# Will this change to a Trainium2 kernel pass its check?

The kernel runs 3 model parts in a row (pe, gru, lumina) on the 8 cores of one Trainium2 chip. It is written with Tile and Bass and kept as a source tree under src/, which a build step joins into one file. The check builds it, runs it in the instruction-level simulator with the race detector on, and compares the outputs with a reference. The source before the change passes.

## The change

~~~diff
--- a/src/common/banks.py
+++ b/src/common/banks.py
@@ -27,6 +27,7 @@
     ("late", (1, 3), "gru", "gru_out", ("gate_rx", "gate_z", "shift", "angles")),
     ("norm_x", (0, 2), "gru_out", "l_in", ()),
     ("rows1_late", (5,), "gru_out", "l_in", ()),
+    ("warm_in", (3,), "l_in", "l_in", ()),
     ("pack", (0, 1, 2), "l_qkv", "l_qkv", ()),
     ("mean", (3, 4, 5), "l_qkv", "l_qkv", ()),
     ("l_v", (6, 7), "l_qkv", "l_qkv", ()),
--- a/src/lumina/enter.py
+++ b/src/lumina/enter.py
@@ -38,11 +38,15 @@
     k.pool.after(k.pe, k.down_done)
     angles = rope.Tables(sb.l_angx, BANK_ANGLES)
     return angles.spread(k, [(sb.l_angn[:, i], out[:, :].rearrange("p (c s b) -> p s c b", s=2, b=16)) for i, out in enumerate((sb.l_cosT, sb.l_sinT))])
+def blank_rows(k):
+    k.pool.after(k.pool, k.pool.n)
+    k.pool.mark(k.nc.gpsimd.memset(k.sb.l_mix[64:128, 1], 0.0))
 def blank(k):
     nc, sb = k.nc, k.sb
     k.pool.after(k.pe, k.down_done)
     k.pool.after(k.pool, k.pool.n)
     nc.gpsimd.memset(sb.l_qa[64:128, :, :], 0.0)
     k.pool.chain(nc.gpsimd.memset(sb.l_ka[64:128, :, :], 1.0))
-    return k.pool.mark(nc.gpsimd.memset(sb.l_va[:, :, :, :], 1.0))
+    k.pool.chain(nc.gpsimd.memset(sb.l_va[:, :, :, :], 1.0))
+    return k.pool.mark(nc.gpsimd.memset(sb.l_w_o[64:128, 1], 0.0))
 
--- a/src/lumina/output.py
+++ b/src/lumina/output.py
@@ -17,7 +17,7 @@
         if m >= 4:
             k.pe.after(*spreads[m - 4])
         nc.tensor.matmul(ps, lhsT=sb.l_w_o[:, 0, cols], rhs=sb.l_mix[:, 0], start=True, stop=False)
-        mark = k.pe.mark(nc.tensor.matmul(ps, lhsT=sb.l_w_o[0:64, 1, cols], rhs=sb.l_mix[0:64, 1], start=False, stop=True))
+        mark = k.pe.mark(nc.tensor.matmul(ps, lhsT=sb.l_w_o[:, 1, cols], rhs=sb.l_mix[:, 1], start=False, stop=True))
         spreads.append(reduce.spread(k, m, ps, mark))
         if m % reduce.HALF == reduce.HALF - 1:
             reduce.send(k, "att", spreads, "nall")
--- a/src/lumina/plan.py
+++ b/src/lumina/plan.py
@@ -53,7 +53,7 @@
     ("l_lnr", V0 + 38400, (P, 2, 256), F32, "l_att", "l_att"),
     ("l_rl", V0 + 40448, (P, 2, 256), F32, "l_att", "l_att"),
     ("l_m2", V0 + 42496, (P, 6), BF, "l_att", "l_att"),
-    ("l_mix", V0 + 42528, (P, 2, 256), BF, "l_att", "l_wo"),
+    ("l_mix", V0 + 42528, (P, 2, 256), BF, "l_in", "l_wo"),
     ("l_send", V0 + 43552, (P, 8, 12, 32), BF, "l_wo", "l_down"),
     ("l_x2", V0 + 18432, (P, 12, 32), F32, "l_wo", "l_down"),
     ("l_x2b", V0 + 19968, (P, 12, 32), BF, "l_wo", "l_wo"),
@@ -67,7 +67,7 @@
     ("l_y", V0 + 29696, (P, 12, 32), BF, "l_down", "end"),
     ("l_yn", V0 + 30464, (32, 1536), BF, "l_down", "end"),
 )
-AFTER_TRUNK = ("l_recv", "l_h2all", "l_PT", "l_lnr", "l_rl", "l_m2", "l_mix", "l_send", "l_x2", "l_x2b", "l_c", "l_sq2", "l_rstd", "l_h2", "l_hid", "l_sg", "l_c2", "l_y", "l_yn", "g_yT")
+AFTER_TRUNK = ("l_recv", "l_h2all", "l_PT", "l_lnr", "l_rl", "l_m2", "l_send", "l_x2", "l_x2b", "l_c", "l_sq2", "l_rstd", "l_h2", "l_hid", "l_sg", "l_c2", "l_y", "l_yn", "g_yT")
 def trunk_use(rows):
     return [row[0] for row in rows if row[0] not in AFTER_TRUNK]
 HEADS_USE = ("k_mats", "k_minus", "pe_y0", "g_hT", "g_w_o", "g_b_o", "g_yT", "l_qa", "l_ka", "l_va", "l_m2", "l_PT", "l_lnr", "l_rl", "l_mix", "l_w_o", "l_send", "l_recv")
--- a/src/schedule.py
+++ b/src/schedule.py
@@ -32,6 +32,8 @@
         project.seed(k, folded, (0,))
         k.pe.after(k.act, narrow)
         project.seed(k, folded, (1,))
+        warm(k, banks.of("warm_in"), 5)
+        enter.blank_rows(k)
         k.x.arrived(k.pool, "nall")
         y0.send(k, 0, 128, sb.pe_y0n[:, 0], (k.act, wide))
         y0.send(k, 128, 32, sb.pe_y0n[0:32, 1], (k.act, narrow))
~~~

## Review

The diff gives l_mix an earlier start, from l_att to l_in, writes l_w_o rows 64 to 127 in blank, and calls warm with bank 3. Which lines of src/ name l_mix, l_w_o, warm or blank, and so who writes, reads and places them?

~~~text
$ grep -rnE 'l_mix|l_w_o|warm|blank|AFTER_TRUNK|trunk_use|HEADS_USE' src
src/pe/first.py:8:def blank(k):
src/pe/first.py:46:            p.blank = blank(k)
src/pe/norm.py:2:from src.common.warm import warm
src/pe/norm.py:33:    warm(k, spare, idle)
src/pe/layer.py:3:from src.common.warm import warm
src/pe/layer.py:41:    warm(k, attention.BANKS_SCORE[1], 12)
src/pe/layer.py:52:            warm(k, banks.of("warm_wo"), 4)
src/pe/layer.py:55:            warm(k, banks.of("warm_wo"), 4)
src/pe/attention.py:70:    k.pe.after(k.pool, p.blank)
src/gru/layer.py:3:from src.common.warm import warm
src/gru/layer.py:18:        self.k, self.g, self.small, self.blank = k, steps.Steps(), small, state.blank(k)
src/gru/layer.py:21:            state.first(self.k, self.g, self.small, self.blank)
src/gru/layer.py:27:        warm(k, banks.of("warm_gru"), 2)
src/gru/state.py:24:def first(k, g, small, blank):
src/gru/state.py:28:    k.act.after(k.pool, blank)
src/gru/state.py:29:    k.dve.after(k.pool, blank)
src/gru/state.py:31:def blank(k):
src/schedule.py:5:from src.common.warm import warm
src/schedule.py:19:    with passage(k, "trunk", plan.trunk_use(sb.rows), (), (y0, y1)):
src/schedule.py:22:        ones, folded, y0_rows = enter.blank(k), fold.Fold(k), mlp.RowsOf(k, y)
src/schedule.py:41:    with passage(k, "heads", plan.HEADS_USE):
src/schedule.py:52:        warm(k, banks.of("warm_wo2"), 12)
src/common/warm.py:1:def warm(k, bank, count):
src/common/banks.py:16:    ("warm_wo", (6,), "wo", "wo", ()),
src/common/banks.py:24:    ("warm_gru", (7,), "gru", "gru", ()),
src/common/banks.py:25:    ("shift", (7, 3), "gru", "gru", ("gate_z", "warm_gru")),
src/common/banks.py:37:    ("warm_att", (7,), "l_att", "l_att", ("l_row",)),
src/common/banks.py:38:    ("early", (7,), "l_att", "l_att", ("l_row", "warm_att")),
src/common/banks.py:43:    ("warm_wo2", (5,), "l_wo", "l_wo", ()),
src/lumina/output.py:3:from src.common.warm import warm
src/lumina/output.py:6:BANKS, BANKS_SUM, BANKS_NORM, BANK_SPARE = (banks.of(n) for n in ("part", "sum", "l_norm", "warm_wo2"))
src/lumina/output.py:13:        k.stream.wait(k.pe, f"l_w_o{i}")
src/lumina/output.py:19:        nc.tensor.matmul(ps, lhsT=sb.l_w_o[:, 0, cols], rhs=sb.l_mix[:, 0], start=True, stop=False)
src/lumina/output.py:20:        mark = k.pe.mark(nc.tensor.matmul(ps, lhsT=sb.l_w_o[0:64, 1, cols], rhs=sb.l_mix[0:64, 1], start=False, stop=True))
src/lumina/output.py:27:    warm(k, BANK_SPARE, 3)
src/lumina/output.py:41:        consts.eps(k, EPS), BANKS_NORM, sb.l_h2[:, :, :], sb.l_g2[:, :], mod.vector(k, SHIFT_M, 0, KC), lambda i: warm(k, BANK_SPARE, (4, 8)[i]), gather,
src/lumina/plan.py:8:    ("l_w_o", W0 + 13824, (P, 2, 1536), BF, "down", "l_wo"),
src/lumina/plan.py:56:    ("l_mix", V0 + 42528, (P, 2, 256), BF, "l_att", "l_wo"),
src/lumina/plan.py:70:AFTER_TRUNK = ("l_recv", "l_h2all", "l_PT", "l_lnr", "l_rl", "l_m2", "l_mix", "l_send", "l_x2", "l_x2b", "l_c", "l_sq2", "l_rstd", "l_h2", "l_hid", "l_sg", "l_c2", "l_y", "l_yn", "g_yT")
src/lumina/plan.py:71:def trunk_use(rows):
(48 lines in all)
~~~

It showed l_w_o placed at W0 + 13824 from down to l_wo, awaited as streams l_w_o{i} in output.py line 13, and l_mix at V0 + 42528. Hazards so far: other tiles at V0 + 42528 during l_in, a stream load of l_w_o against the memset, bank 3. In which order does src/schedule.py, a hunk of the diff, issue them?

~~~text
$ cat -n src/schedule.py | sed -n '1,66p'
1	from concourse import mybir
2	from src.common import banks, tables
3	from src.common.results import Rows
4	from src.common.sections import passage
5	from src.common.warm import warm
6	from src.gru import layer as gru
7	from src.gru.output import rows as rows_of
8	from src.lumina import enter, fold, plan, project
9	from src.lumina import layer as lumina
10	from src.lumina import mlp as mlp_of_lumina
11	from src.pe import layer as pe
12	from src.pe import mlp
13	def run(k):
14	    with k.tc.manual_schedule(engines={mybir.EngineType.SP}):
15	        stages(k)
16	def stages(k):
17	    sb = k.sb
18	    y0, y1, y2 = Rows(k, "y0", 160, 1024), Rows(k, "y1", 96, 768), Rows(k, "y2", 32, 1536)
19	    with passage(k, "trunk", plan.trunk_use(sb.rows), (), (y0, y1)):
20	        y, entry, angles = pe.run(k)
21	        angles.spread(k)
22	        ones, folded, y0_rows = enter.blank(k), fold.Fold(k), mlp.RowsOf(k, y)
23	        g, late = gru.run(k, entry, lambda: lumina.prefetch_late(k), folded, angles.make)
24	        x, free = enter.norm_and_send(k, g, late, lambda: y0_rows.turn(range(4)))
25	        folded.scale()
26	        folded.weights()
27	        last = rows_of(k, sb.l_xT[:, :, :], (k.dve, x), banks.of("rows1_late"), sb.g_y1[:, 1], k.act)
28	        y0_rows.turn(range(4, 8))
29	        wide, narrow = y0_rows.copy()
30	        for line, mark in free:
31	            k.pe.after(line, mark)
32	        project.seed(k, folded, (0,))
33	        k.pe.after(k.act, narrow)
34	        project.seed(k, folded, (1,))
35	        k.x.arrived(k.pool, "nall")
36	        y0.send(k, 0, 128, sb.pe_y0n[:, 0], (k.act, wide))
37	        y0.send(k, 128, 32, sb.pe_y0n[0:32, 1], (k.act, narrow))
38	        y1.send(k, 64, 32, sb.g_y1[0:32, 1], (k.act, last))
39	        turns, v = project.run(k, folded, angles.mark, ones)
40	    early = gru.Early(k, g)
41	    with passage(k, "heads", plan.HEADS_USE):
42	        lumina.weigh_heads(k, turns, v, early)
43	    def send_early():
44	        mark = early.rows()
45	        k.x.arrived(k.pool, "att1")
46	        y1.send(k, 0, 64, sb.g_y1[0:64, 0], mark)
47	    with passage(k, "middle", plan.MIDDLE_USE, (y0, y1)):
48	        x2 = lumina.middle(k, x, send_early)
49	        for out in (y0, y1):
50	            out.arrived(k, k.sp)
51	        k.x.arrived(k.sp, "h2b")
52	        warm(k, banks.of("warm_wo2"), 12)
53	        tables.use(k, tables.SILU)
54	    y0.store(k, k.outs[0], 10)
55	    y1.store(k, k.outs[1], 6)
56	    with passage(k, "tail", plan.TAIL_USE, (y2,)):
57	        mlp_of_lumina.run(k, x2, lambda cols, ready: y2.send(k, 0, 32, sb.l_yn[:, cols], ready, cols=cols))
58	        k.x.departed(k.pool, k.x.sent)
59	        y2.arrived(k, k.sp)
60	    y2.store(k, k.outs[2], 2)
~~~

It showed blank issued at line 22 and the new calls landing between lines 34 and 35, inside the trunk passage that closes before heads. HEADS_USE and trunk_use then both list l_mix. Which other tiles does src/lumina/plan.py place on l_mix's and l_w_o's bytes, and which stages does each live in?

~~~text
$ cat -n src/lumina/plan.py | sed -n '1,80p'
1	from src.common.names import BF, F32, P
2	from src.pe.plan import A0, W_DN
3	W0 = 68608
4	V0 = 4096
5	L0, L1 = A0, A0 + 29184 + 18048
6	ROWS = (
7	    ("l_w_qkv", W0, (P, 12, 576), BF, "down", "l_qkv"),
8	    ("l_w_o", W0 + 13824, (P, 2, 1536), BF, "down", "l_wo"),
9	    ("l_w_mod0", A0 + 29184, (P, 12, 640), BF, "wo", "wo"),
10	    ("l_w_mod3", A0 + 44544, (P, 12, 128), BF, "wo", "wo"),
11	    ("l_w_mod1", 4096, (P, 12, 256), BF, "att", "wo"),
12	    ("l_w_mod2", A0 + 20736, (P, 12, 128), BF, "wo", "wo"),
13	    ("l_w_gate", W0 + 47616, (P, 12, 512), BF, "gru", "l_ff"),
14	    ("l_w_up", W0 + 59904, (P, 12, 512), BF, "gru", "l_ff"),
15	    ("l_w_down", W0 + 72192, (P, 4, 1536), BF, "gru", "l_down"),
16	    ("l_silu", 3264, (P, 12), BF, "start", "wo"),
17	    ("l_modown", 3296, (P, 9), F32, "start", "gru"),
18	    ("l_mod", 3360, (P, 8, 9), F32, "start", "end"),
19	    ("l_g1", 3648, (P, 12), F32, "start", "end"),
20	    ("l_g2", 3712, (P, 12), F32, "start", "end"),
21	    ("l_th", 3776, (P, 12), F32, "start", "gru"),
22	    ("l_c0", 3872, (P, 12), F32, "start", "gru"),
23	    ("l_nT", L0 + 1536, (P, 6, 32), BF, "l_in", "l_in"),
24	    ("l_cx", L0 + 1920, (P, 6, 32), F32, "l_in", "l_in"),
25	    ("l_sqx", L0 + 2688, (P, 6, 32), BF, "l_in", "l_in"),
26	    ("l_rx", L0 + 3072, (P, 2, 32), F32, "l_in", "l_in"),
27	    ("l_nall", L0 + 7680, (P, 8, 6, 32), BF, "up", "l_qkv"),
28	    ("l_sh", 3936, (P, 12), BF, "start", "end"),
29	    ("l_brow", W0 + 22272, (P, 576), BF, "gru", "l_qkv"),
30	    ("l_f0", L0 + 5120, (P, 576), F32, "gru", "l_in"),
31	    ("l_f1", L0 + 10752, (P, 576), F32, "gru", "l_in"),
32	    ("l_f2", L0 + 13056, (P, 576), F32, "gru", "l_in"),
33	    ("l_f3", L0 + 15360, (P, 576), F32, "gru", "l_in"),
34	    ("l_f4", L0 + 52480, (P, 576), F32, "gru", "l_in"),
35	    ("l_f5", W0 + 19968, (P, 576), F32, "gru", "l_in"),
36	    ("l_xT", L1, (P, 6, 32), BF, "l_in", "l_wo"),
37	    ("l_angx", W0 + 84480, (P, 8, 2, 32, 2), BF, "gru", "l_in"),
38	    ("l_angn", L0 + 7424, (P, 2, 2, 32), BF, "up", "l_in"),
39	    ("l_cosT", W0 + 86784, (P, 256), BF, "gru", "l_qkv"),
40	    ("l_sinT", W0 + 87296, (P, 256), BF, "gru", "l_qkv"),
41	    ("l_recv", V0, (P, 8, 384), BF, "l_in", "l_down"),
42	    ("l_h2all", V0 + 6144, (P, 8, 12, 32), BF, "l_in", "l_ff"),
43	    ("l_sq", V0 + 18432, (P, 3, 256), BF, "l_qkv", "l_qkv"),
44	    ("l_rs", V0 + 19968, (P, 3, 256), F32, "l_qkv", "l_qkv"),
45	    ("l_ln", V0 + 23040, (P, 3, 256), F32, "l_qkv", "l_qkv"),
46	    ("l_qg", V0 + 26112, (P, 3, 256), BF, "l_qkv", "l_qkv"),
47	    ("l_t1", V0 + 27648, (P, 3, 256), BF, "l_qkv", "l_qkv"),
48	    ("l_t2", V0 + 29184, (P, 3, 256), BF, "l_qkv", "l_qkv"),
49	    ("l_qa", W_DN + 19456, (P, 3, 256), BF, "gru", "l_att"),
50	    ("l_ka", W_DN + 20992, (P, 3, 256), BF, "gru", "l_att"),
51	    ("l_va", W_DN + 22528, (P, 2, 3, 128), BF, "gru", "l_att"),
52	    ("l_PT", V0 + 35328, (P, 3, 2, 256), BF, "l_att", "l_att"),
53	    ("l_lnr", V0 + 38400, (P, 2, 256), F32, "l_att", "l_att"),
54	    ("l_rl", V0 + 40448, (P, 2, 256), F32, "l_att", "l_att"),
55	    ("l_m2", V0 + 42496, (P, 6), BF, "l_att", "l_att"),
56	    ("l_mix", V0 + 42528, (P, 2, 256), BF, "l_att", "l_wo"),
57	    ("l_send", V0 + 43552, (P, 8, 12, 32), BF, "l_wo", "l_down"),
58	    ("l_x2", V0 + 18432, (P, 12, 32), F32, "l_wo", "l_down"),
59	    ("l_x2b", V0 + 19968, (P, 12, 32), BF, "l_wo", "l_wo"),
60	    ("l_c", V0 + 20736, (P, 12, 32), F32, "l_wo", "l_wo"),
61	    ("l_sq2", V0 + 22272, (P, 12, 32), BF, "l_wo", "l_wo"),
62	    ("l_rstd", V0 + 23040, (P, 2, 32), F32, "l_wo", "l_wo"),
63	    ("l_h2", V0 + 23296, (P, 12, 32), BF, "l_wo", "l_wo"),
64	    ("l_hid", V0 + 24064, (P, 4, 256), BF, "l_ff", "l_down"),
65	    ("l_sg", V0 + 26112, (P, 2, 256), F32, "l_ff", "l_ff"),
66	    ("l_c2", V0 + 28160, (P, 12, 32), F32, "l_down", "l_down"),
67	    ("l_y", V0 + 29696, (P, 12, 32), BF, "l_down", "end"),
68	    ("l_yn", V0 + 30464, (32, 1536), BF, "l_down", "end"),
69	)
70	AFTER_TRUNK = ("l_recv", "l_h2all", "l_PT", "l_lnr", "l_rl", "l_m2", "l_mix", "l_send", "l_x2", "l_x2b", "l_c", "l_sq2", "l_rstd", "l_h2", "l_hid", "l_sg", "l_c2", "l_y", "l_yn", "g_yT")
71	def trunk_use(rows):
72	    return [row[0] for row in rows if row[0] not in AFTER_TRUNK]
73	HEADS_USE = ("k_mats", "k_minus", "pe_y0", "g_hT", "g_w_o", "g_b_o", "g_yT", "l_qa", "l_ka", "l_va", "l_m2", "l_PT", "l_lnr", "l_rl", "l_mix", "l_w_o", "l_send", "l_recv")
74	MIDDLE_USE = ("k_mats", "k_eps", "g_yT", "g_y1", "l_mod", "l_g2", "l_recv", "l_x2", "l_xT", "l_x2b", "l_c", "l_sq2", "l_rstd", "l_h2", "l_h2all")
75	TAIL_USE = (
76	    "k_mats", "l_mod", "l_recv", "l_x2", "l_h2all", "l_w_gate", "l_w_up", "l_w_down", "l_sg", "l_hid", "l_send", "l_c2", "l_y", "l_yn",
77	)
~~~

The order of src/schedule.py is known: blank at line 22, the new memset after line 34. Who places bytes near the V0 and W0 regions, and which line defines passage?

~~~text
$ grep -rnE 'V0|W0|def passage|class Stream|def wait|def load|def after|def mark|def chain' src
src/gru/plan.py:3:W0 = 4096
src/gru/plan.py:6:    ("g_w_in", W0, (P, 6, 2304), BF, "down", "gru"),
src/gru/plan.py:7:    ("g_w_back", W0 + 27648, (P, 6, 2304), BF, "down", "gru"),
src/gru/plan.py:8:    ("g_w_o", W0 + 55296, (P, 6, 768), BF, "down", "l_wo"),
src/common/sections.py:3:def passage(k, name, uses, rows=(), sends=()):
src/common/lines.py:7:    def mark(self, inst):
src/common/lines.py:11:    def chain(self, inst):
src/common/lines.py:15:    def after(self, line, value):
src/common/lines.py:22:    def load(self, engine, out, in_):
src/common/stream.py:2:class Stream:
src/common/stream.py:21:    def wait(self, line, key):
src/common/consts.py:20:def load(k, batch):
src/common/vectors.py:35:def load_early(k, batch):
src/common/vectors.py:41:def load_late(k, batch):
src/build.py:158:def load(name):
src/lumina/plan.py:3:W0 = 68608
src/lumina/plan.py:4:V0 = 4096
src/lumina/plan.py:7:    ("l_w_qkv", W0, (P, 12, 576), BF, "down", "l_qkv"),
src/lumina/plan.py:8:    ("l_w_o", W0 + 13824, (P, 2, 1536), BF, "down", "l_wo"),
src/lumina/plan.py:13:    ("l_w_gate", W0 + 47616, (P, 12, 512), BF, "gru", "l_ff"),
src/lumina/plan.py:14:    ("l_w_up", W0 + 59904, (P, 12, 512), BF, "gru", "l_ff"),
src/lumina/plan.py:15:    ("l_w_down", W0 + 72192, (P, 4, 1536), BF, "gru", "l_down"),
src/lumina/plan.py:29:    ("l_brow", W0 + 22272, (P, 576), BF, "gru", "l_qkv"),
src/lumina/plan.py:35:    ("l_f5", W0 + 19968, (P, 576), F32, "gru", "l_in"),
src/lumina/plan.py:37:    ("l_angx", W0 + 84480, (P, 8, 2, 32, 2), BF, "gru", "l_in"),
src/lumina/plan.py:39:    ("l_cosT", W0 + 86784, (P, 256), BF, "gru", "l_qkv"),
src/lumina/plan.py:40:    ("l_sinT", W0 + 87296, (P, 256), BF, "gru", "l_qkv"),
src/lumina/plan.py:41:    ("l_recv", V0, (P, 8, 384), BF, "l_in", "l_down"),
src/lumina/plan.py:42:    ("l_h2all", V0 + 6144, (P, 8, 12, 32), BF, "l_in", "l_ff"),
src/lumina/plan.py:43:    ("l_sq", V0 + 18432, (P, 3, 256), BF, "l_qkv", "l_qkv"),
src/lumina/plan.py:44:    ("l_rs", V0 + 19968, (P, 3, 256), F32, "l_qkv", "l_qkv"),
src/lumina/plan.py:45:    ("l_ln", V0 + 23040, (P, 3, 256), F32, "l_qkv", "l_qkv"),
src/lumina/plan.py:46:    ("l_qg", V0 + 26112, (P, 3, 256), BF, "l_qkv", "l_qkv"),
src/lumina/plan.py:47:    ("l_t1", V0 + 27648, (P, 3, 256), BF, "l_qkv", "l_qkv"),
src/lumina/plan.py:48:    ("l_t2", V0 + 29184, (P, 3, 256), BF, "l_qkv", "l_qkv"),
src/lumina/plan.py:52:    ("l_PT", V0 + 35328, (P, 3, 2, 256), BF, "l_att", "l_att"),
src/lumina/plan.py:53:    ("l_lnr", V0 + 38400, (P, 2, 256), F32, "l_att", "l_att"),
src/lumina/plan.py:54:    ("l_rl", V0 + 40448, (P, 2, 256), F32, "l_att", "l_att"),
src/lumina/plan.py:55:    ("l_m2", V0 + 42496, (P, 6), BF, "l_att", "l_att"),
src/lumina/plan.py:56:    ("l_mix", V0 + 42528, (P, 2, 256), BF, "l_att", "l_wo"),
(53 lines in all)
~~~

W0 in gru/plan.py is 4096, so g_w_back runs from 31744 to 59392 until gru; l_mix starts at 4096 + 42528 = 46624, inside it. The memset must follow the GRU reads. src/common/sections.py line 3 defines passage: what does it make of its uses, now with l_mix in trunk?

~~~text
$ cat -n src/common/sections.py | sed -n '1,50p'
1	from contextlib import contextmanager
2	@contextmanager
3	def passage(k, name, uses, rows=(), sends=()):
4	    fin = k.tc.alloc_semaphore(f"fin_{name}")
5	    lines = (k.pe, k.act, k.dve, k.pool)
6	    done = {(fin, len(lines)): [*k.sb.whole(uses), *(r.buf[:, :, :] for r in sends)]}
7	    done |= {(r.got, 1): [r.buf[:, :, :]] for r in rows}
8	    with k.tc.tile_critical(name=name, done=done):
9	        yield
10	        for line in lines:
11	            line.after(line, line.n)
12	            line.e.nop().then_inc(fin, 1)
~~~

The earlier listings placed l_w_o from down and l_mix over g_w_back. The memsets stand in src/lumina/enter.py, a file of the diff. Which waits does the Pool line take in blank and in norm_and_send before blank_rows, and do they follow the last GRU read of g_w_back?

~~~text
$ cat -n src/lumina/enter.py | sed -n '1,50p'
1	from src.common import banks, consts, norm, rope
2	from src.common.lines import Batch
3	from src.common.names import ACT, ALU, P
4	from src.lumina import load
5	from src.lumina.config import EPS, GRU_WIDTH, OWN, XC
6	BANK_ANGLES, BANKS_NORM = banks.of("angles"), banks.of("norm_x")
7	def norm_and_send(k, g, late, idle):
8	    nc, sb = k.nc, k.sb
9	    parts, n = [], OWN
10	    for i in range(2):
11	        chunks = slice(3 * i, 3 * i + 3)
12	        k.dve.after(k.pe, late.add(g, i))
13	        x = k.dve.mark(nc.vector.tensor_copy(sb.l_xT[:, chunks], late.banks[i]))
14	        parts += [(sb.l_xT[:, c], k.dve, x) for c in range(3 * i, 3 * i + 3)]
15	    row = lambda ap: ap.unsqueeze(1).broadcast_to([P, XC, n])
16	    k.dve.after(k.pe, norm.sums(k, parts, BANKS_NORM[0], n))
17	    k.dve.after(k.dve, x)
18	    idle()
19	    mean = row(sb.bank(BANKS_NORM[0])[:, 0:n])
20	    centred = k.dve.mark(nc.vector.scalar_tensor_tensor(out=sb.l_cx[:, :, :], in0=mean, scalar=-1.0 / GRU_WIDTH, in1=sb.l_xT[:, :, :], op0=ALU.mult, op1=ALU.add))
21	    k.act.after(k.dve, centred)
22	    squared = k.act.mark(nc.scalar.activation(out=sb.l_sqx[:, :, :], in_=sb.l_cx[:, :, :], func=ACT.Square))
23	    total = norm.sums(k, [(sb.l_sqx[:, c], k.act, squared) for c in range(XC)], BANKS_NORM[1], n)
24	    root = norm.root(k, BANKS_NORM[1], n, total, GRU_WIDTH, consts.eps(k, EPS), sb.l_rx[:, 1], sb.l_rx[:, 0])
25	    k.dve.after(k.act, root)
26	    k.dve.after(k.dve, centred)
27	    normed = k.dve.mark(nc.vector.tensor_mul(sb.l_nT[:, :, :], sb.l_cx[:, :, :], row(sb.l_rx[:, 0])))
28	    k.pool.after(k.dve, normed)
29	    k.x.gather("nall", sb.l_nall[:, :, :, :].rearrange("p r c t -> p r (c t)"), sb.l_nT[:, :, :].rearrange("p c t -> p (c t)"), (k.pool, "mod"))
30	    return x, ((k.act, root), (k.dve, normed))
31	def load_angles(k):
32	    batch = Batch(k.tc, "l_angles")
33	    load.angles(k, batch)
34	    return batch
35	def spread_angles(k, batch):
36	    sb = k.sb
37	    batch.done(k.pool)
38	    k.pool.after(k.pe, k.down_done)
39	    angles = rope.Tables(sb.l_angx, BANK_ANGLES)
40	    return angles.spread(k, [(sb.l_angn[:, i], out[:, :].rearrange("p (c s b) -> p s c b", s=2, b=16)) for i, out in enumerate((sb.l_cosT, sb.l_sinT))])
41	def blank(k):
42	    nc, sb = k.nc, k.sb
43	    k.pool.after(k.pe, k.down_done)
44	    k.pool.after(k.pool, k.pool.n)
45	    nc.gpsimd.memset(sb.l_qa[64:128, :, :], 0.0)
46	    k.pool.chain(nc.gpsimd.memset(sb.l_ka[64:128, :, :], 1.0))
47	    return k.pool.mark(nc.gpsimd.memset(sb.l_va[:, :, :, :], 1.0))
~~~

passage line 6 ties each tile in uses to one finish of four lines; enter.py lines 12, 25 to 28 order Pool after normed, which follows late.add on PE. Open: who writes l_mix after zeroing. output.py reads it; the neighbour src/lumina/attention.py likely fills it. Which rows does it write?

~~~text
$ cat -n src/lumina/attention.py | sed -n '1,62p'
1	from src.common import banks, softmax
2	from src.common.names import ACT, AXIS, P
3	from src.common.warm import warm
4	from src.lumina.config import HEADS, SCALE, TILES, TOKENS
5	BANKS_MAX, BANKS_ROW, BANKS_SCORE, BANKS_OUT, BANK_SPARE = (banks.of(n) for n in ("l_max", "l_row", "l_score", "l_out", "warm_att"))
6	def run(k, turns, v, idle):
7	    nc, sb = k.nc, k.sb
8	    maxima, rows, probs, done = {}, {}, {}, {}
9	    turns[2].hold(k.pe)
10	    k.pe.after(k.act, v)
11	    for h in range(HEADS):
12	        ps = sb.bank(BANKS_MAX[h])
13	        for t in range(TILES):
14	            inst = nc.tensor.matmul(ps[:, t * TOKENS : (t + 1) * TOKENS], lhsT=sb.l_qa[:, h, t * P : (t + 1) * P], rhs=sb.l_ka[:, h], start=True, stop=True)
15	        k.dve.after(k.pe, k.pe.mark(inst))
16	        maxima[h] = k.dve.mark(nc.vector.reduce_max(out=sb.l_m2[:, 2 * h : 2 * h + 2], in_=ps.rearrange("p (t n) -> p t n", t=TILES), axis=AXIS.X))
17	    ring = softmax.Pass(BANKS_ROW)
18	    for h in range(HEADS):
19	        rows[h] = softmax.max_rows(k, sb.l_m2[:, 2 * h : 2 * h + 2], maxima[h], TILES, ring, sb.l_qa[64:65, h], k.act)
20	    for h in range(HEADS):
21	        ps = sb.bank(BANKS_SCORE[h])
22	        k.pe.after(k.act, rows[h])
23	        for t in range(TILES):
24	            inst = nc.tensor.matmul(ps[:, t * TOKENS : (t + 1) * TOKENS], lhsT=sb.l_ka[:, h, t * P : (t + 1) * P], rhs=sb.l_qa[:, h], start=True, stop=True)
25	        k.act.after(k.pe, k.pe.mark(inst))
26	        probs[h] = k.act.mark(nc.scalar.activation(out=sb.l_PT[:, h].rearrange("p t n -> p (t n)"), in_=ps, func=ACT.Exp, scale=SCALE))
27	    for h in range(HEADS):
28	        k.pe.after(k.dve, maxima[h])
29	        warm(k, BANK_SPARE, 1)
30	        for t in range(TILES):
31	            done[h] = softmax.value_unit(k, sb.bank(BANKS_OUT[h])[:, 0:TOKENS], sb.l_va[:, t, h], sb.l_PT[:, h, t], probs[h], t == 0, t == TILES - 1)
32	    idle()
33	    mixed = {}
34	    for group in ((0, 1), (2,)):
35	        slot = group[0] // 2
36	        for h in group:
37	            mine, sums = softmax.halves(h == 1)
38	            k.act.after(k.pe, done[h])
39	            inst = softmax.log(k, sb.l_lnr[mine, slot], sb.bank(BANKS_OUT[h])[sums, 0:TOKENS])
40	        k.act.chain(inst)
41	        rows = slice(0, 64 * len(group))
42	        k.dve.after(k.act, k.act.mark(softmax.inverse(k, sb.l_rl[rows, slot], sb.l_lnr[rows, slot])))
43	        for h in group:
44	            mine = softmax.halves(h == 1)[0]
45	            k.dve.after(k.pe, done[h])
46	            mixed[h] = k.dve.mark(nc.vector.tensor_mul(sb.l_mix[mine, h // 2], sb.bank(BANKS_OUT[h])[mine, 0:TOKENS], sb.l_rl[mine, slot]))
47	    return mixed
~~~

The l_w_o load is behind load in src/lumina/load.py, imported by enter.py line 4. Which lines load rows of l_w_o, place A0 and W_DN, define whole, and give warm its operands and bank 3 its users?

~~~text
$ grep -rnE 'w_o|^A0|W_DN|A0 \+|def whole|def warm|nc.tensor.matmul\(bank|down_done|, (3,|3\)|\(3' src
grep: Unmatched ( or \(
~~~

The attention lines answered: line 46 writes l_mix by head, head 2 in slot 1 and rows set by softmax.halves(False). The pattern of the l_w_o question was malformed and showed nothing. Which lines load w_o, set A0 and W_DN, define whole and warm, and set down_done?

~~~text
$ grep -rnE 'l_w_|w_o\b|"w_o|^A0|W_DN|def whole|def warm|down_done|def halves|^def (w_o|weights|attention)|nc.gpsimd.memset' src
src/main.py:19:        self.up_done, self.wo_done, self.down_done, self.cols, self.mod, self.norms, self.send_free = {}, 0, 0, 0, 0, None, 0
src/main.py:31:        "lumina_w_q": by_column, "lumina_w_k": by_column, "lumina_w_v": by_column, "lumina_w_o": by_row,
src/pe/first.py:10:    k.pool.chain(nc.gpsimd.memset(sb.pe_va[:, :, 64:192], 1.0))
src/pe/first.py:11:    k.pool.chain(nc.gpsimd.memset(sb.pe_qa[64:128, :, :], 0.0))
src/pe/first.py:12:    return k.pool.chain(nc.gpsimd.memset(sb.pe_ka[64:128, :, :], 1.0))
src/pe/output.py:29:        k.stream.wait(k.pe, f"w_o{i}")
src/pe/output.py:36:            inst = nc.tensor.matmul(ps, lhsT=sb.w_o[:, r, m * P : (m + 1) * P], rhs=sb.pe_mixall[:, r], start=(r == 0), stop=(r == KC - 1))
src/pe/mlp.py:47:    k.down_done = k.pe.n
src/pe/plan.py:2:W_QKV, W_O, W_UP, W_DN, A0 = 4096, 10240, 26624, 92160, 157696
src/pe/plan.py:3:X_TILES = W_DN + 45056
src/pe/plan.py:7:    ("w_o", W_O, (P, 8, 1024), BF, "start", "wo"),
src/pe/plan.py:9:    ("w_dn", W_DN, (P, DN_HEAD, 1024), BF, "start", "down"),
src/pe/plan.py:10:    ("w_dn_tail", W_DN + DN_HEAD * 2048, (P, 32 - DN_HEAD, 1024), BF, "att", "down"),
src/pe/plan.py:13:    ("pe_hn", W_DN + 32768, (P, 4, 1024), BF, "start", "qkv"),
src/pe/plan.py:16:    ("pe_t2", W_DN + 40960, (P, 2, 512), BF, "start", "qkv"),
src/pe/plan.py:26:    ("pe_angx", W_DN + 43008, (P, 8, 2, 32, 2), BF, "start", "qkv"),
src/pe/load.py:20:    src = k.ins["pe_w_o"][:, :].rearrange("(k p) n -> p k n", p=128)
src/pe/load.py:21:    return [(f"w_o{i}", k.sb.w_o[:, 4 * i : 4 * i + 4], src[:, 4 * i : 4 * i + 4]) for i in range(2)]
src/gru/output.py:18:            k.stream.wait(k.pe, f"g_w_o{i}")
src/gru/output.py:27:                    lhs = sb.g_w_o[:, c, at : at + P]
src/gru/state.py:32:    return k.pool.chain(k.nc.gpsimd.memset(k.sb.g_hT[:, :, :, :], 0.0))
src/gru/plan.py:2:from src.pe.plan import A0, W_DN
src/gru/plan.py:8:    ("g_w_o", W0 + 55296, (P, 6, 768), BF, "down", "l_wo"),
src/gru/plan.py:23:    ("g_y1", W_DN + 16384, (P, 2, 768), BF, "gru", "l_wo"),
src/gru/load.py:10:    return by_unit("g_w_o", k.sb.g_w_o, k.ins["gru_w_o"])
src/common/warm.py:1:def warm(k, bank, count):
src/common/arena.py:28:    def whole(self, names):
src/common/consts.py:26:    nc.gpsimd.memset(sb.k_neghalf[:, :], -0.5)
src/common/consts.py:27:    nc.gpsimd.memset(sb.k_32th[:, :], 1 / 32)
src/common/consts.py:29:        inst = nc.gpsimd.memset(sb.k_eps[:, i : i + 1], eps)
src/common/softmax.py:47:def halves(odd):
src/lumina/output.py:13:        k.stream.wait(k.pe, f"l_w_o{i}")
src/lumina/output.py:19:        nc.tensor.matmul(ps, lhsT=sb.l_w_o[:, 0, cols], rhs=sb.l_mix[:, 0], start=True, stop=False)
src/lumina/output.py:20:        mark = k.pe.mark(nc.tensor.matmul(ps, lhsT=sb.l_w_o[0:64, 1, cols], rhs=sb.l_mix[0:64, 1], start=False, stop=True))
src/lumina/layer.py:7:        k.stream.pieces(key, pieces, [(k.pe, k.down_done)], 3)
src/lumina/mlp.py:16:            inst = nc.tensor.matmul(gate, lhsT=sb.l_w_gate[:, c, j * P : (j + 1) * P], rhs=sb.l_h2all[:, :, c], start=(c == 0), stop=(c == KC - 1))
src/lumina/mlp.py:22:            inst = nc.tensor.matmul(up, lhsT=sb.l_w_up[:, c, j * P : (j + 1) * P], rhs=sb.l_h2all[:, :, c], start=(c == 0), stop=(c == KC - 1))
src/lumina/mlp.py:39:            inst = nc.tensor.matmul(ps, lhsT=sb.l_w_down[:, j, m * P : (m + 1) * P], rhs=sb.l_hid[:, j], start=(j == 0), stop=(j == HC - 1))
src/lumina/project.py:22:        inst = nc.tensor.matmul(ps, lhsT=sb.l_w_qkv[:, c, i * P : (i + 1) * P], rhs=sb.l_nall[:, :, c], start=False, stop=(c == XC - 1), skip_group_check=True)
src/lumina/project.py:42:            inst = nc.tensor.matmul(rows, lhsT=sb.l_nall[:, 4 * t + i, c], rhs=sb.l_w_qkv[:, c, 384:576], start=False, stop=(c == XC - 1), skip_group_check=True)
(71 lines in all)
~~~

The last lines showed neither load of l_w_o nor bank users; src/lumina/layer.py line 7 makes the stream pieces it pushes wait for down_done, and A0 is 157696, so L0 tiles lie above l_mix. Which tiles outside lumina live into l_in or later, which bank rows hold 3, and which rows does each access to l_w_o and l_mix take?

~~~text
$ grep -rnE '^    \("[^l][^"]*", .*"(l_in|l_qkv|l_att|l_wo|l_ff|l_down|end)"\),|\("[a-z0-9_]+", \(([0-7], )*3(,|\))|sb\.l_w_o|sb\.l_mix|lumina_w_o"\]|"l_w_o' src
src/pe/plan.py:43:    ("pe_y0", A0 + 19200, (P, 8, 160), BF, "down", "l_att"),
src/pe/plan.py:44:    ("pe_y0n", A0 + 21760, (P, 2, 1024), BF, "down", "l_qkv"),
src/gru/plan.py:8:    ("g_w_o", W0 + 55296, (P, 6, 768), BF, "down", "l_wo"),
src/gru/plan.py:12:    ("g_hT", G0 + 1920, (P, 6, 7, 32), BF, "down", "l_wo"),
src/gru/plan.py:18:    ("g_b_o", G0 + 11520, (1, 768), BF, "down", "l_wo"),
src/gru/plan.py:23:    ("g_y1", W_DN + 16384, (P, 2, 768), BF, "gru", "l_wo"),
src/gru/plan.py:24:    ("g_yT", A0 + 17664, (P, 6, 64), BF, "gru", "l_wo"),
src/common/banks.py:5:    ("k", (3,), "start", "qkv", ()),
src/common/banks.py:9:    ("max", (0, 1, 2, 3), "qkv", "att", ("tile", "q", "k")),
src/common/banks.py:12:    ("own", (2, 3), "wo", "wo", ()),
src/common/banks.py:13:    ("wo", (0, 1, 2, 3), "wo", "wo", ("own",)),
src/common/banks.py:17:    ("up", (0, 1, 2, 3, 6, 7, 4, 5), "up", "up", ("mod",)),
src/common/banks.py:18:    ("down", (0, 1, 2, 3), "down", "down", ()),
src/common/banks.py:21:    ("gate_z", (2, 3), "gru", "gru", ()),
src/common/banks.py:25:    ("shift", (7, 3), "gru", "gru", ("gate_z", "warm_gru")),
src/common/banks.py:27:    ("late", (1, 3), "gru", "gru_out", ("gate_rx", "gate_z", "shift", "angles")),
src/common/banks.py:31:    ("mean", (3, 4, 5), "l_qkv", "l_qkv", ()),
src/common/banks.py:34:    ("l_max", (3, 4, 5), "l_att", "l_att", ()),
src/common/banks.py:35:    ("l_out", (3, 4, 5), "l_att", "l_att", ("l_max",)),
src/common/banks.py:42:    ("l_norm", (3, 4), "l_wo", "l_wo", ()),
src/common/banks.py:46:    ("part2", (3, 4, 5, 7), "l_down", "l_down", ()),
src/common/consts.py:5:    ("k_mats", 0, (P, 4, P), BF, "start", "end"),
src/common/consts.py:6:    ("k_minus", 1024, (P, P), BF, "start", "end"),
src/common/consts.py:7:    ("k_neghalf", 3200, (P, 1), F32, "start", "end"),
src/common/consts.py:8:    ("k_eps", 3232, (P, 2), F32, "start", "end"),
src/common/consts.py:9:    ("k_32th", 3968, (P, 1), BF, "start", "end"),
src/common/vectors.py:17:    ("v_cols", 2048, (P, P), F32, "start", "end"),
src/common/vectors.py:18:    ("v_bols", 2560, (P, 8), F32, "start", "end"),
src/common/vectors.py:19:    ("v_bdls", 2592, (P, 8), F32, "start", "end"),
src/common/vectors.py:20:    ("v_ba", 2624, (P, 8), BF, "start", "end"),
src/common/vectors.py:21:    ("v_ga", 1536, (P, 8), BF, "start", "end"),
src/common/vectors.py:22:    ("v_gaf", 1568, (P, 8), F32, "start", "end"),
src/common/vectors.py:23:    ("v_cqk", 2656, (P, 2), F32, "start", "end"),
src/common/vectors.py:24:    ("v_st", 1600, (P, 3, 2, 6), F32, "start", "end"),
src/common/vectors.py:25:    ("v_mv", 1760, (P, 3, 2), F32, "start", "end"),
src/common/vectors.py:26:    ("v_rs", 3840, (P, 3), F32, "start", "end"),
src/lumina/output.py:13:        k.stream.wait(k.pe, f"l_w_o{i}")
src/lumina/output.py:19:        nc.tensor.matmul(ps, lhsT=sb.l_w_o[:, 0, cols], rhs=sb.l_mix[:, 0], start=True, stop=False)
src/lumina/output.py:20:        mark = k.pe.mark(nc.tensor.matmul(ps, lhsT=sb.l_w_o[0:64, 1, cols], rhs=sb.l_mix[0:64, 1], start=False, stop=True))
src/lumina/plan.py:8:    ("l_w_o", W0 + 13824, (P, 2, 1536), BF, "down", "l_wo"),
(44 lines in all)
~~~

It showed common, pe and gru survivors starting in start, down or gru, thus beside g_w_back, which holds l_mix's bytes; late (1, 3) is the gru_out user of bank 3, copied at enter.py line 13. The 40 lines printed held no load of l_w_o. Does src/lumina/load.py, imported in enter.py line 4, write rows 64 to 127 of slot 1?

~~~text
$ cat -n src/lumina/load.py | sed -n '1,50p'
1	def rows(k, name):
2	    return k.ins[name][:, :].rearrange("(k p) n -> p k n", p=128)
3	def projection_weights(k):
4	    ins, sb = k.ins, k.sb
5	    q, key, v = rows(k, "lumina_w_q"), rows(k, "lumina_w_k"), rows(k, "lumina_w_v")
6	    parts = ((0, q[:, :, 0:128]), (128, key[:, :, 0:128]), (256, q[:, :, 128:192]), (320, key[:, :, 128:192]), (384, v))
7	    return [(f"l_qkv{i}", sb.l_w_qkv[:, :, at : at + src.shape[2]], src) for i, (at, src) in enumerate(parts)]
8	def output_weights(k):
9	    w, sb = k.ins["lumina_w_o"], k.sb
10	    return [("l_w_o0", sb.l_w_o[:, 0], w[0:128, :]), ("l_w_o1", sb.l_w_o[0:64, 1], w[128:192, :])]
11	def mod_weights(k):
12	    sb, src = k.sb, rows(k, "lumina_w_mod")
13	    parts = ((sb.l_w_mod1, 768, 256), (sb.l_w_mod0, 0, 640), (sb.l_w_mod2, 640, 128), (sb.l_w_mod3, 1024, 128))
14	    return [(f"l_mod{i}", dst[:, :, :], src[:, :, at : at + n]) for i, (dst, at, n) in enumerate(parts)]
15	def mlp_weights(k):
16	    sb, out = k.sb, []
17	    for key, dst, name in (("l_gate", sb.l_w_gate, "lumina_w_gate"), ("l_up", sb.l_w_up, "lumina_w_up")):
18	        src = rows(k, name)
19	        out.append((key, [(dst[:, c], src[:, c]) for c in range(src.shape[1])]))
20	    src = rows(k, "lumina_w_down")
21	    out.append(("l_down", [(sb.l_w_down[:, c, at : at + 512], src[:, c, at : at + 512]) for c in range(src.shape[1]) for at in range(0, 1536, 512)]))
22	    return out
23	def angles(k, batch):
24	    for i, name in enumerate(("lumina_cos", "lumina_sin")):
25	        batch.load(k.nc.gpsimd, k.sb.l_angn[:, i], k.ins[name][:, :].rearrange("(t p) d -> p t d", p=128))
~~~

Open besides the load of l_w_o: warm writes bank 3 after project.seed at schedule.py lines 32 and 34, while banks.py line 31 gives mean (3, 4, 5). What does warm read and write, and which banks does seed fill?

~~~text
$ grep -rnE 'seed|in range\(count|bank\(bank|sb\.bank\(.*start|"pack"|"mean"|"l_v"|PACK|BANKS_MEAN|BANKS_V|skip_group_check|k_mats' src
src/pe/project.py:39:        ps = sb.bank(bank)[:, 0:n]
src/pe/project.py:58:            k.nc.scalar.activation(out=k.sb.pe_qb[:, which, 0:n], in_=k.sb.bank(bank)[:, 0:n], func=ACT.Identity, bias=k.sb.v_cqk[:, which : which + 1], scale=1.0)
src/gru/output.py:7:        self.banks = [k.sb.bank(bank)[:, 0 : self.each * self.n].rearrange("p (m t) -> p m t", t=self.n) for bank in banks]
src/gru/output.py:8:    def seed(self):
src/gru/output.py:13:            k.nc.tensor.matmul(chunk[m], lhsT=sb.k_ident[:, :], rhs=rhs, start=m % self.each == 0, stop=False, skip_group_check=True)
src/gru/output.py:16:            k.nc.tensor.matmul(chunk[m], lhsT=lhs, rhs=sb.k_ones[0:1, 0 : self.n], start=False, stop=False, skip_group_check=True)
src/gru/output.py:35:        return self.k.nc.tensor.matmul(self.banks[i][:, m], lhsT=lhs, rhs=rhs, start=False, stop=c == KC - 1, skip_group_check=True)
src/gru/layer.py:25:    def seed():
src/gru/layer.py:28:        late.seed()
src/gru/layer.py:32:    steps.run(k, g, entry.last, {0: start, 4: beside((angles, fold.shift)), 5: seed}, fills)
src/gru/layer.py:40:        self.part.seed()
src/gru/state.py:10:    flags = dict(start=first, stop=last, skip_group_check=True)
src/gru/state.py:11:    a, b = (k.sb.bank(bank)[:, 0 : GROUPS * SEQ] for bank in (BANK_A, BANK_B))
src/gru/state.py:18:    a, b = (sb.bank(bank)[:, 0 : GROUPS * SEQ].rearrange("p (j b) -> p j b", b=SEQ) for bank in (BANK_A, BANK_B))
src/gru/steps.py:17:        inst = k.nc.tensor.matmul(out[32 * j : 32 * j + 32, 0:n], lhsT=lhs, rhs=rhs, start=start, stop=stop, skip_group_check=True)
src/schedule.py:32:        project.seed(k, folded, (0,))
src/schedule.py:34:        project.seed(k, folded, (1,))
src/common/norm.py:7:    ps = k.sb.bank(bank)[:, 0:n]
src/common/norm.py:15:    m = k.act.mark(nc.scalar.activation(out=ln, in_=k.sb.bank(bank)[:, 0:n], func=ACT.Ln, scale=1.0 / width, bias=eps))
src/common/norm.py:22:    mean = sb.bank(banks[0])[:, 0:n].unsqueeze(1).broadcast_to([P, chunks, n])
src/common/norm.py:54:    centred = k.dve.chain(nc.vector.scalar_tensor_tensor(out=c, in0=row(sb.bank(banks[0])[:, 0:n]), scalar=-1.0 / width, in1=x, op0=ALU.mult, op1=ALU.add))
src/common/warm.py:2:    rhs = k.sb.k_mats[:, :, :].rearrange("p a b -> p (a b)")
src/common/warm.py:3:    for _ in range(count):
src/common/warm.py:4:        k.nc.tensor.matmul(k.sb.bank(bank), lhsT=k.sb.k_ident[:, :], rhs=rhs, start=True, stop=True)
src/common/banks.py:30:    ("pack", (0, 1, 2), "l_qkv", "l_qkv", ()),
src/common/banks.py:31:    ("mean", (3, 4, 5), "l_qkv", "l_qkv", ()),
src/common/banks.py:32:    ("l_v", (6, 7), "l_qkv", "l_qkv", ()),
src/common/consts.py:5:    ("k_mats", 0, (P, 4, P), BF, "start", "end"),
src/common/consts.py:19:    sb.k_ident, sb.k_turn, sb.k_head, sb.k_ones = (sb.k_mats[:, i] for i in range(4))
src/common/consts.py:24:    batch.load(nc.scalar, sb.k_mats[:, :, :].rearrange("p a b -> p (a b)"), packed[:, :])
src/common/rope.py:44:    ps = sb.bank(bank)[:, 0:n]
src/common/softmax.py:14:    ps = k.sb.bank(bank, 2)
src/common/softmax.py:24:    ps = k.sb.bank(bank)[64:65, 0 : count * P]
src/common/softmax.py:26:    for i in range(count):
src/common/softmax.py:36:    ps = k.sb.bank(bank)[:, 0 : len(keys) * n].rearrange("p (t n) -> p t n", n=n)
src/lumina/reduce.py:20:    ps = k.sb.bank(bank)[:, 0 : HALF * OWN]
src/lumina/project.py:4:BANKS, BANKS_MEAN, BANKS_V = banks.of("pack"), banks.of("mean"), banks.of("l_v")
src/lumina/project.py:12:def seed(k, fold, tiles):
src/lumina/project.py:14:        fold.seed(k.sb.bank(BANKS[i])[:, 0:TOKENS], i * P, P, True)
src/lumina/project.py:16:        fold.seed(k.sb.bank(BANKS_V[t])[:, 0:192], 384, 192, False)
(54 lines in all)
~~~

load.py line 10 writes l_w_o slot 1 in rows 0:64 alone, so the DMA does not meet the new memset. project.py lines 14 and 16 seed BANKS and BANKS_V, which banks.py lists as (0, 1, 2) and (6, 7); warm starts and stops bank 3 itself. Unread: lines.py, arena.py, softmax.halves, G0. Does the check accept the changed kernel?

## Verdict

1. The change widens the second output matmul to 128 rows, zeroes rows 64:128 of slot 1 in l_w_o and l_mix, and adds warm matmuls in bank 3.
2. Bytes: l_mix is 46624 to 47648, inside g_w_back (31744 to 59392, until gru). The late output marks follow the GRU on PE; enter.py 12, 13, 16 to 28 carry PE through DVE to normed, and Pool waits for it before blank_rows. The listed pe and gru survivors start by gru, beside g_w_back; lumina neighbours l_m2 and l_send do not overlap.
3. l_w_o: rows 64:128 of slot 1 are outside the load (load.py 10). Beneath lay w_up; blank waits for down_done (enter.py 43).
4. Readers: l_mix leaves AFTER_TRUNK, so passage trunk closes over it and l_w_o (sections.py 6 to 12); both stand in HEADS_USE. attention.py 46 puts head 2 in slot 1 through halves(False), likely rows 0:64 by line 41. The added product is 0 times 0.
5. Bank 3: late's reader is the DVE copy; PE waits for normed (schedule.py 30, 31) before warm. Seeds use 0, 1, 2, 6, 7; mean follows on PE.
6. Blocking: blank_rows waits for Pool's own earlier work, ahead of nall. The weightiest risk, g_w_back, is closed by step 2. Open but light: line helpers and arena placement code were unread.

Forecast: passes.

## The check

~~~text
tile_stack_pe_gru_lumina.py: 47 modules, 1983 lines
Relative error of output 0 in the simulator: 2.944e-03
Relative error of output 1 in the simulator: 4.073e-03
Relative error of output 2 in the simulator: 4.553e-03
1 passed
~~~

## What the pass rests on

The run printed 1 passed with relative errors of 2.944e-03 to 4.553e-03. The order that weighs most is blank_rows behind the readers of g_w_back. Which lines of src/gru load g_w_back, read it on an engine, and make the Pool line wait while the GRU runs?

~~~text
$ grep -rnE 'w_back|pool|gpsimd|stream' src/gru
src/gru/output.py:18:            k.stream.wait(k.pe, f"g_w_o{i}")
src/gru/layer.py:9:            k.stream.push(key, out, in_, [(k.pe, mark)])
src/gru/layer.py:13:        k.pool.after(line, mark)
src/gru/state.py:28:    k.act.after(k.pool, blank)
src/gru/state.py:29:    k.dve.after(k.pool, blank)
src/gru/state.py:32:    return k.pool.chain(k.nc.gpsimd.memset(k.sb.g_hT[:, :, :, :], 0.0))
src/gru/state.py:49:    g.state[s] = k.dve.mark(nc.vector.stream_shuffle(sb.g_h[:, :], sb.g_hs[:, :], SWAP))
src/gru/plan.py:7:    ("g_w_back", W0 + 27648, (P, 6, 2304), BF, "down", "gru"),
src/gru/steps.py:29:        inst = by_gate(k, k.sb.g_hT[:, c, s], k.sb.g_w_back[:, c], gate, out, start and c == 0, c == KC - 1)
src/gru/steps.py:38:        k.stream.wait(k.pe, f"g_w_back{i}")
src/gru/steps.py:66:        k.stream.wait(k.pe, f"g_w_in{i}")
src/gru/load.py:8:    return by_unit("g_w_back", k.sb.g_w_back, k.ins["gru_w_back"])
src/gru/load.py:13:    batch.load(nc.gpsimd, sb.g_b_in[:, :], ins["gru_b_in"][:].rearrange("(r n) -> r n", r=1))
src/gru/load.py:14:    batch.load(nc.gpsimd, sb.g_b_o[:, :], ins["gru_b_o"][:].rearrange("(r n) -> r n", r=1))
src/gru/load.py:18:            batch.load(nc.gpsimd, sb.g_hb[at : at + 16, :], ins["gru_h0"][:, EACH * j : EACH * (j + 1)])
~~~

It showed g_w_back read by PE at steps.py line 29, its stream waited for by PE at steps.py line 38, and a Pool wait at gru/layer.py line 13 with arguments not yet printed. What does gru/layer.py issue on Pool, and does its run end with any Pool wait on the last steps?

~~~text
$ cat -n src/gru/layer.py | sed -n '1,55p'
1	from src.common import banks, tables
2	from src.common.lines import Batch
3	from src.common.warm import warm
4	from src.gru import load, output, state, steps
5	def prefetch(k, between):
6	    up = k.up_done
7	    for items, mark in ((load.input_weights(k), up[0]), (load.recurrent_weights(k), up[3]), (between, up[7]), (load.output_weights(k), up[7])):
8	        for key, out, in_ in items:
9	            k.stream.push(key, out, in_, [(k.pe, mark)])
10	def small_loads(k, free):
11	    batch = Batch(k.tc, "gru_small")
12	    for line, mark in free:
13	        k.pool.after(line, mark)
14	    load.small(k, batch)
15	    return batch
16	class Entry:
17	    def __init__(self, k, small):
18	        self.k, self.g, self.small, self.blank = k, steps.Steps(), small, state.blank(k)
19	    def chunk(self, c, mark):
20	        if c == 0:
21	            state.first(self.k, self.g, self.small, self.blank)
22	        self.last = mark
23	def run(k, entry, start, fold, angles):
24	    g, late = entry.g, output.Output(k, 2, 1, banks.of("late"))
25	    def seed():
26	        k.pe.after(k.act, fold.rows)
27	        warm(k, banks.of("warm_gru"), 2)
28	        late.seed()
29	    def beside(parts):
30	        return lambda: [part() for part in parts]
31	    fills = {s: fold.scale for s in range(5)} | {5: fold.keep_shift}
32	    steps.run(k, g, entry.last, {0: start, 4: beside((angles, fold.shift)), 5: seed}, fills)
33	    tables.use(k, tables.ATTENTION)
34	    return g, late
35	class Early:
36	    def __init__(self, k, g):
37	        self.k, self.g = k, g
38	    def make(self):
39	        self.part = output.Output(self.k, 0, 2, (banks.of("early"),))
40	        self.part.seed()
41	        self.made = self.part.add(self.g, 0)
42	    def keep(self):
43	        k = self.k
44	        k.act.after(k.pe, self.made)
45	        self.kept = k.act.mark(k.nc.scalar.copy(k.sb.g_yT[:, :, :], self.part.banks[0]))
46	    def rows(self):
47	        k = self.k
48	        return k.act, output.rows(k, k.sb.g_yT[:, :, :], (k.act, self.kept), banks.of("rows1_early"), k.sb.g_y1[:, 0], k.act)
~~~

The PE reads g_w_back at src/gru/steps.py line 29. Does any of the GRU steps in steps.py make Pool follow those reads?

~~~text
$ cat -n src/gru/steps.py | sed -n '10,80p'
10	        self.heads, self.tails, self.state, self.read, self.added = {}, {}, {}, {}, {}
11	def by_gate(k, lhs, rows, gates, out, start, stop):
12	    cols = GATES[gates]
13	    n = EACH * len(range(3)[cols])
14	    gate = rows.rearrange("p (g n) -> p g n", g=3)
15	    for j in range(GROUPS):
16	        rhs = gate[:, cols, EACH * j : EACH * (j + 1)]
17	        inst = k.nc.tensor.matmul(out[32 * j : 32 * j + 32, 0:n], lhsT=lhs, rhs=rhs, start=start, stop=stop, skip_group_check=True)
18	    return inst
19	def input_pieces(k, pair, gates, out):
20	    sb, x0 = k.sb, SEQ * (FIRST_BLOCK + 2 * pair)
21	    calls = [lambda c=c: by_gate(k, sb.pe_y0[:, c, x0 : x0 + 2 * SEQ], sb.g_w_in[:, c], gates, out, c == 0, False) for c in range(KC)]
22	    return [*calls, lambda: by_gate(k, sb.k_ones[0:1, 0:32], sb.g_b_in[:, :], gates, out, False, True)]
23	def pair_pieces(k, pair):
24	    rx, z = input_pieces(k, pair, "r n", k.sb.bank(BANKS_RX[pair % 2])), input_pieces(k, pair, "z", k.sb.bank(BANKS_Z[pair % 2]))
25	    return [*rx, z[0], z[-1], *z[1:-1]]
26	def of_state(k, g, s, gate, out, start):
27	    for c in range(KC):
28	        k.pe.after(k.act if c < 4 else k.dve, (g.heads if c < 4 else g.tails)[s])
29	        inst = by_gate(k, k.sb.g_hT[:, c, s], k.sb.g_w_back[:, c], gate, out, start and c == 0, c == KC - 1)
30	    return k.pe.mark(inst)
31	def products(k, g, s):
32	    sb, pair = k.sb, s // 2
33	    rx, z, h = sb.bank(BANKS_RX[pair % 2]), sb.bank(BANKS_Z[pair % 2]), sb.bank(BANK_H)
34	    pieces = pair_pieces(k, 0) if s == 0 else []
35	    for call in pieces[: KC + 1]:
36	        call()
37	    for i in range(8):
38	        k.stream.wait(k.pe, f"g_w_back{i}")
39	    marks = [of_state(k, g, s, "r", rx, False), of_state(k, g, s, "n", h, s % 2 == 0)]
40	    for call in pieces[KC + 1 :]:
41	        call()
42	    return [*marks, of_state(k, g, s, "z", z, False)]
43	def gates(k, g, s, marks, fill):
44	    nc, sb = k.nc, k.sb
45	    rx, z, h = sb.bank(BANKS_RX[s // 2 % 2]), sb.bank(BANKS_Z[s // 2 % 2]), sb.bank(BANK_H)
46	    k.act.after(k.pe, marks[0])
47	    sig_r = k.act.mark(nc.scalar.activation(out=sb.g_r[:, :], in_=rx[:, 0:EACH], func=ACT.Sigmoid))
48	    k.dve.after(k.act, sig_r)
49	    k.dve.after(k.pe, marks[1])
50	    k.dve.chain(nc.vector.tensor_mul(sb.g_t[:, :], sb.g_r[:, :], h[:, 0:EACH]))
51	    g.added[s] = k.dve.mark(nc.vector.tensor_add(sb.g_t[:, :], sb.g_t[:, :], rx[:, EACH : 2 * EACH]))
52	    fill()
53	    k.act.after(k.pe, marks[2])
54	    k.act.after(k.dve, g.read.get(s - 1))
55	    sig_z = k.act.mark(nc.scalar.activation(out=sb.g_z[:, :], in_=z[:, 0:EACH], func=ACT.Sigmoid))
56	    k.act.after(k.dve, g.added[s])
57	    tanh = k.act.mark(nc.scalar.activation(out=sb.g_n[:, :], in_=sb.g_t[:, :], func=ACT.Tanh))
58	    k.dve.after(k.act, sig_z)
59	    k.dve.after(k.dve, g.state[s - 1])
60	    zh = k.dve.mark(state.old(k, sb.g_zhb[:, :]))
61	    k.dve.after(k.act, tanh)
62	    return zh, k.dve.mark(state.minus_new(k, sb.g_nub[:, :]))
63	def run(k, g, y_last, calls, fills):
64	    sb = k.sb
65	    for i in range(2):
66	        k.stream.wait(k.pe, f"g_w_in{i}")
67	    k.pe.after(k.dve, y_last)
68	    pieces = []
69	    for s in range(STEPS):
70	        zh, new = gates(k, g, s, products(k, g, s), fills.get(s, lambda: None))
71	        if s % 2 == 0 and s + 2 < STEPS:
72	            pieces = pair_pieces(k, s // 2 + 1)
73	        if s in calls:
74	            calls[s]()
75	        ahead, behind = FILL[s % 2]
76	        for call in pieces[:ahead]:
77	            call()
78	        state.turn(k, g, s + 1, zh, new, lambda: state.old(k, sb.g_zh[:, :]))
79	        for call in pieces[ahead : ahead + behind]:
80	            call()
~~~

gru/layer.py showed no Pool wait on a GRU step at the end of its run; steps.py line 29 has PE read g_w_back, and no Pool line stands in steps.py 10 to 80. Moving blank_rows ahead of norm_and_send takes away its place behind the wait of enter.py line 28. Does the memset then conflict with g_w_back?

The Pool wait for normed in enter.py line 28 stands ahead of blank_rows in program order; normed follows late.add, which PE issues after the GRU products. It guards the bytes of g_w_back that l_mix reuses, which PE reads at steps.py line 29. With blank_rows issued straight after gru.run, ahead of norm_and_send, Pool's memset likely has no order behind those reads or behind the load of g_w_back, and the race detector should report a data race on these bytes.

~~~diff
--- a/src/schedule.py
+++ b/src/schedule.py
@@ -21,6 +21,7 @@
         angles.spread(k)
         ones, folded, y0_rows = enter.blank(k), fold.Fold(k), mlp.RowsOf(k, y)
         g, late = gru.run(k, entry, lambda: lumina.prefetch_late(k), folded, angles.make)
+        enter.blank_rows(k)
         x, free = enter.norm_and_send(k, g, late, lambda: y0_rows.turn(range(4)))
         folded.scale()
         folded.weights()
@@ -33,7 +34,6 @@
         k.pe.after(k.act, narrow)
         project.seed(k, folded, (1,))
         warm(k, banks.of("warm_in"), 5)
-        enter.blank_rows(k)
         k.x.arrived(k.pool, "nall")
         y0.send(k, 0, 128, sb.pe_y0n[:, 0], (k.act, wide))
         y0.send(k, 128, 32, sb.pe_y0n[0:32, 1], (k.act, narrow))
~~~

Data race: the race detector should stop the run with RaceCondition between Pool's memset of l_mix and an access to g_w_back, likely the PE reads of the last GRU steps or the load of g_w_back.

~~~text
tile_stack_pe_gru_lumina.py: 47 modules, 1983 lines
E   concourse.bass_interp.WorkerRaceCondition: Worker process crashed during simulation: 1 (exit code 1), 2 (exit code 1), 3 (exit code 1), 4 (exit code 1), 5 (exit code 1), 6 (exit code 1), 7 (exit code 1), 8 (exit code 1)
E   Worker 1 raised bass_rust.RaceCondition: Single-core race (core 0)
E   WRITE(timed_kernel/l_mix_224) without proper synchronization with prior op WRITE(timed_kernel/g_w_back_157) that updates stream_3 to 80, but this WRITE only waited on stream_3 >= 64. The prior op is SDMA packets on HWDGE queue of SP (qSPDynamicHW) engines 0,1,2,3,4,5,6,7,8,9,10,11,12,13,14,15 (#56 on engine 0).
E   Prior Instruction I-2161 :  SP DMACopy wait:S[stream_3]>=64 out=[dt.bfloat16@timed_kernel/g_w_back_157_set+6912:[[13824, 128], [1, 2304]]] in=[dt.bfloat16@gru_w_back_set+1327104:[[2304, 128], [1, 2304]]] queue=qSPDynamicHW mode=Copy oob_is_err=True cce_op=AluOpType.bypass single_packet=False ant_dge_precooked=True  update:S[stream_3]+=16 layer=timed_kernel
E   Current Instruction I-3496 :  PL Memset wait:S[line_pool]>=48 out=[dt.bfloat16@timed_kernel/l_mix_224_set+33024:[[512, 64], [1, 256]]] mode=Const constant=0  update:S[line_pool]++1 layer=timed_kernel
E   Prior WRITE AP: PhysicalAccessPattern(ap=[[13824, 128], [1, 2304]], offset=6912, dtype=dt.bfloat16, dynamic_ap_info=None, memref='timed_kernel/g_w_back_157', memsetref='timed_kernel/g_w_back_157_set', shape_register=None, bass_ap=None)
E   Current WRITE AP: PhysicalAccessPattern(ap=[[512, 64], [1, 256]], offset=33024, dtype=dt.bfloat16, dynamic_ap_info=None, memref='timed_kernel/l_mix_224', memsetref='timed_kernel/l_mix_224_set', shape_register=None, bass_ap=None)
E   Shadow view of prior WRITE:1281
E   Shadow view of current WRITE:1723
E   Prior Instruction Traceback:
E     File "test_sim_stack_pe_gru_lumina.py", line 1161, in test_tile_stack_pe_gru_lumina
E       _rtest()
E     File "test_sim_stack_pe_gru_lumina.py", line 867, in test_tile_stack_pe_gru_lumina
E       _ret = tile_stack_pe_gru_lumina_kernel(tc, ins, outs)
E     File "src/main.py:36, in tile_stack_pe_gru_lumina_kernel
E       schedule__run(k)
E     File "src/schedule.py:15, in schedule__run
E       schedule__stages(k)
E     File "src/schedule.py:20, in schedule__stages
E       y, entry, angles = pe_layer__run(k)
E     File "src/pe/layer.py:62, in pe_layer__run
E       gru_layer__prefetch(k, lumina_load__projection_weights(k))
E     File "src/gru/layer.py:9, in gru_layer__prefetch
E       k.stream.push(key, out, in_, [(k.pe, mark)])
E     File "src/common/stream.py:14, in push
E       self.sp.e.dma_start(out=out, in_=in_).then_inc(self.sems[lane], 16)
E   Current Instruction Traceback:
E     File "test_sim_stack_pe_gru_lumina.py", line 1161, in test_tile_stack_pe_gru_lumina
E       _rtest()
E     File "test_sim_stack_pe_gru_lumina.py", line 867, in test_tile_stack_pe_gru_lumina
E       _ret = tile_stack_pe_gru_lumina_kernel(tc, ins, outs)
E     File "src/main.py:36, in tile_stack_pe_gru_lumina_kernel
E       schedule__run(k)
E     File "src/schedule.py:15, in schedule__run
E       schedule__stages(k)
E     File "src/schedule.py:24, in schedule__stages
E       lumina_enter__blank_rows(k)
E     File "src/lumina/enter.py:43, in lumina_enter__blank_rows
E       k.pool.mark(k.nc.gpsimd.memset(k.sb.l_mix[64:128, 1], 0.0))
E   caused by RuntimeError: in instruction I-3496: OpDebugInfo(OpDebugInfoData { op_name: None, tensorizer_id: None, filename: Some("tile_stack_pe_gru_lumina.py"), lineno: Some(737), bass_funcname: Some("lumina_enter__blank_rows"), kernel_name: Some("test_tile_stack_pe_gru_lumina:timed_kernel"), 
E   (The other workers' errors are in this exception's `raised`, and on stderr.)
1 failed
~~~

## Why

By src/lumina/plan.py and src/gru/plan.py, l_mix lies inside g_w_back's bytes. A streamed load fills g_w_back; PE waits for it at src/gru/steps.py line 38 and reads it at line 29. In the version that passed, blank_rows follows norm_and_send, where Pool waits for normed, a DVE mark behind late.add on PE. With blank_rows moved ahead of norm_and_send, worker 1 raised RaceCondition: the load brings stream_3 to 80, while Pool's memset had waited only for stream_3 >= 64. The move does not isolate the normed wait from whatever else Pool waits for in between, and no run tested the l_w_o memset or bank 3 separately. In these runs, writes to l_mix issued after norm_and_send held, whereas the memset issued before it raced with the load of g_w_back.

Read before the verdict: src/schedule.py:1-66, src/lumina/plan.py:1-80, src/common/sections.py:1-50, src/lumina/enter.py:1-50, src/lumina/attention.py:1-62, src/lumina/load.py:1-50.
